# Will this change to a Trainium2 kernel pass its check?

The kernel runs 3 model parts in a row (pythia1b, helium, granmoe) on the 8 cores of one Trainium2 chip. It is written with Tile and Bass and kept as a source tree under src/, which a build step joins into one file. The check builds it, runs it in the instruction-level simulator with the race detector on, and compares the outputs with a reference. The source before the change passes.

## The change

~~~diff
--- a/src/granmoe/plan.py
+++ b/src/granmoe/plan.py
@@ -12,7 +12,7 @@
         self.angle_row = a("tail", 4992, "g_angle_row", [1, 64], BF, (0, 6))
         self.w_o = a("mlp", 36864, "g_w_o", [P, 1024], BF, (8, 10))
         self.keys = [a("hm", 3072 * j, f"g_keys{j}", [P, 24, 64], BF, (8, 9)) for j in range(3)]
-        self.v = [a("att", 5376 + 3072 * j, f"g_v{j}", [P, 24, 64], BF, (5, 10)) for j in range(3)]
+        self.v = [a("att", 5376 + 3072 * j, f"g_v{j}", [P, 24, 64], BF, (10, 10)) for j in range(3)]
         self.kt = a("early", 0, "g_kt", [P, PAIRS, KEYS], BF, (9, 10))
         self.y1 = a("small", 0, "g_y1", [P, K, ROWS], BF, (0, 11))
         self.sq = a("early", 14720, "g_sq", [P, K, ROWS], BF, (10, 10))
--- a/src/helium/norm.py
+++ b/src/helium/norm.py
@@ -2,12 +2,10 @@
 from src.common.names import ACT, ALU, AX
 from src.common.order import wait
 from src.helium.config import EPS, K, ROWS
-def gains(k, s):
-    nc, p, marks = k.nc, k.he, []
-    for j in range(2):
-        for r in range(8):
-            marks.append(k.dve.up(nc.vector.tensor_scalar_mul(p.h[j][:, r, :], k.py.y[j][:, r, :], k.col("helium_g_m", 2 * r + j))))
-        s.frees(marks[-1], k.py.y[j])
+def gains(k, s, j):
+    nc, p = k.nc, k.he
+    marks = [k.dve.up(nc.vector.tensor_scalar_mul(p.h[j][:, r, :], k.py.y[j][:, r, :], k.col("helium_g_m", 2 * r + j))) for r in range(8)]
+    s.frees(marks[-1], k.py.y[j])
     return marks
 def squares(k, s):
     nc, p = k.nc, k.he
--- a/src/helium/plan.py
+++ b/src/helium/plan.py
@@ -14,7 +14,7 @@
         self.acc = a("small", 9472, "h_acc", [P, 2, ROWS], F32, (8, 8))
         self.sums = a("small", 11008, "h_sums", [P, ROWS], BF, (8, 8))
         self.seen = a("small", 9472, "h_seen", [1, 16], BF, (10, 10))
-        self.h = [a("part", 6144 + 3072 * j, f"h{j}", [P, 8, ROWS], BF, (8, 8)) for j in range(2)]
+        self.h = [a("att", 5376 + 3072 * j, f"h{j}", [P, 8, ROWS], BF, (8, 8)) for j in range(2)]
         self.hid = [a("hid", 384 * f, f"h_hid{f}", [P, ROWS], BF, (8, 9)) for f in range(len(FF))]
         self.part = [a("part", 6144 + 3072 * j, f"h_part{j}", [P, 8, ROWS], BF, (9, 10)) for j in range(2)]
         self.recv = [a("late", 3072 * j, f"h_recv{j}", [P, 8, ROWS], BF, (9, 11)) for j in range(2)]
--- a/src/pythia1b/fold.py
+++ b/src/pythia1b/fold.py
@@ -1,12 +1,15 @@
 from src.common import evacuate, fold
 from src.common.names import ALU
+from src.common.order import wait
 from src.pythia1b.config import HALF, columns
 def tile_on_dve(k, s, half, j):
     nc, p = k.nc, k.py
     recv, out, acc = p.recv[half][j], p.own[half][j], p.acc[half]
+    wait(k.nc.vector, k.mark.get("acc"))
     done, m = fold.parts_on_dve(k, acc, recv)
     m = k.dve.up(nc.vector.tensor_tensor(out=acc[:, 0, :], in0=acc[:, 0, :], in1=acc[:, 1, :], op=ALU.add), after=m)
     there = k.dve.up(nc.vector.scalar_tensor_tensor(out=out[:], in0=acc[:, 0, :], scalar=p.bias[:, j:j + 1], in1=p.xct[:, j, columns(half)], op0=ALU.add, op1=ALU.add), after=m)
+    k.mark["acc"] = there
     s.frees(done, recv)
     s.frees(there, out, acc, p.bias, p.xct)
     return there
--- a/src/pythia1b/plan.py
+++ b/src/pythia1b/plan.py
@@ -19,10 +19,10 @@
         self.mv = a("att", 14496, "mv", [P, 2, 3], F32, (1, 2))
         self.var = a("att", 14528, "var", [P, 2, 2], F32, (1, 2))
         self.split = a("att", 14560, "split", [P, 2, 2, 3], BF, (1, 2))
-        self.mean = a("part", 6144, "mean_bc", [P, ROWS], F32, (2, 7))
-        self.root = a("part", 7680, "root_bc", [P, ROWS], F32, (2, 7))
+        self.mean = a("part", 6144, "mean_bc", [P, ROWS], F32, (2, 8))
+        self.root = a("part", 7680, "root_bc", [P, ROWS], F32, (2, 8))
         self.tmp = [a("part", 9216 + 1536 * i, f"tmp{i}", [P, ROWS], F32, (2, 2)) for i in range(2)]
-        self.pre = [a("part", 9216 + 768 * i, f"pre{i}", [P, HALF], F32, (3, 6)) for i in range(4)]
+        self.pre = [a("part", 9216 + 768 * i, f"pre{i}", [P, HALF], F32, (3, 8)) for i in range(4)]
         self.folded = a("const", 1632, "folded", [P, 14, 2], F32, (2, 6))
         self.up_bias = a("const", 1760, "up_bias", [P, FF_TILES, 2], F32, (2, 6))
         self.soft = a("const", 1536, "soft", [Q, 4, 4], F32, (3, 4))
--- a/src/pythia1b/up.py
+++ b/src/pythia1b/up.py
@@ -3,26 +3,29 @@
 from src.common.order import wait
 from src.pythia1b import norm
 from src.pythia1b.config import HALF, K, LATE, columns
-def tile(k, s, half, f):
+def product(k, s, half, f):
+    p = k.py
+    bank = k.banks.next(s)
+    first = columns(half).start
+    n = HALF + 2 if half == LATE else HALF
+    pairs = [(p.w_up[c // 4][:, c % 4, f * P:(f + 1) * P], p.hm[:, c, first:first + n]) for c in range(K)]
+    done = matmul.group(k, bank, bank.f[:, 0:n], pairs)
+    s.frees(done, p.hm, *p.w_up)
+    return bank, done
+def finish(k, s, half, f, bank, done):
     nc, p = k.nc, k.py
-    bank, pre, kept = k.banks.next(s), p.pre[f % 4], p.folded[:, 6 + f, :]
-    rows = columns(half)
-    n = HALF + 2 if half == LATE else HALF
-    pairs = [(p.w_up[c // 4][:, c % 4, f * P:(f + 1) * P], p.hm[:, c, rows.start:rows.start + n]) for c in range(K)]
-    done = matmul.group(k, bank, bank.f[:, 0:n], pairs)
-    m = None
+    pre, kept, m = p.pre[f % 4], p.folded[:, 6 + f, :], None
     if half == LATE:
         wait(nc.vector, done)
         m = k.dve.up(nc.vector.tensor_tensor(out=kept, in0=bank.f[:, HALF:HALF + 2], in1=p.up_bias[:, f, :], op=ALU.add))
         s.frees(m, p.up_bias)
-    m = norm.centre(k, bank, done, HALF, rows, pre, kept[:, 0:1], m, k.mark.get(("pre", f % 4)))
+    m = norm.centre(k, bank, done, HALF, columns(half), pre, kept[:, 0:1], m, k.mark.get(("pre", f % 4)))
     wait(nc.scalar, m)
     there = k.act.up(nc.scalar.activation(out=p.hid[half][f][:], in_=pre[:], func=ACT.Gelu_apprx_tanh, bias=kept[:, 1:2], scale=1.0))
     k.mark["hid", half, f] = k.mark["pre", f % 4] = there
     s.frees(there, p.hid[half][f], pre, p.folded)
     s.frees(m, p.mean, p.root, p.folded)
-    s.frees(done, p.hm, *p.w_up)
 def tiles(k, s, half, which):
     for f in which:
-        tile(k, s, half, f)
+        finish(k, s, half, f, *product(k, s, half, f))
 
--- a/src/schedule.py
+++ b/src/schedule.py
@@ -82,41 +82,41 @@
         wait(k.nc.vector, k.mark["hid", EARLY, 0])
         fold.tile_on_dve(k, s, LATE, 0)
         up.tiles(k, s, EARLY, (1, 2))
-    k.x.gather_tiles(p.y[0][:], p.own[LATE][0][:])
+        fold.tile_on_dve(k, s, LATE, 1)
+        up.tiles(k, s, EARLY, (3, 4))
+    for j in range(2):
+        k.x.gather_tiles(p.y[j][:], p.own[LATE][j][:])
+def helium(k):
+    p = k.py
     with Section(k) as s:
-        fold.tile(k, s, LATE, 1)
-    k.x.gather_tiles(p.y[1][:], p.own[LATE][1][:])
-    with Section(k) as s:
-        up.tiles(k, s, EARLY, (3, 4))
-        wait(k.nc.sync, k.mark["hid", EARLY, 4])
+        last = [(f, *up.product(k, s, EARLY, f)) for f in (5, 6, 7)]
+        up.finish(k, s, EARLY, *last[0])
+        wait(k.nc.sync, k.mark["hid", EARLY, 5])
         k.stream.run(s, helium_load.gate_up(k, 1))
-        up.tiles(k, s, EARLY, (5, 6, 7))
-        rows.turn(k, s, p.own[LATE], (0, 1), p.rows[LATE], p.rows[LATE][:, :, 0])
-    rows.send(k, p.late_rows, p.rows[LATE])
-def helium(k):
-    with Section(k) as s:
+        gains = helium_norm.gains(k, s, 0)
+        for one in last[1:]:
+            up.finish(k, s, EARLY, *one)
         k.nc.scalar.preload_act_table(ACT.Sqrt)
-        gains = helium_norm.gains(k, s)
+        gains += helium_norm.gains(k, s, 1)
         total = helium_norm.squares(k, s)
         first = [gate.first_products(k, s, gains), *(gate.products(k, s, f) for f in (1, 2))]
         root = helium_norm.root(k, s, total)
         for f, made in enumerate(first):
             gate.finish(k, s, f, *made, root)
+        rows.turn(k, s, p.own[LATE], (0, 1), p.rows[LATE], p.rows[LATE][:, :, 0])
         gate.tiles(k, s, (3,), root)
+    rows.send(k, p.late_rows, p.rows[LATE])
     with Section(k) as s:
         gate.tiles(k, s, (4, 5, 6), root)
         keys.pad(k, s)
         k.stream.run(s, helium_load.down(k))
+        k.stream.run(s, granmoe_load.projections(k))
         k.stream.run(s, granmoe_load.output(k))
-        k.stream.run(s, granmoe_load.cache(k, "k"))
-        k.stream.run(s, granmoe_load.projections(k))
     with Section(k) as s:
         helium_down.tiles(k, s, range(8))
     k.x.scatter_parts(k.he.recv[0][:], k.he.part[0][:])
     with Section(k) as s:
-        wait(k.nc.sync, helium_down.tiles(k, s, range(8, 12)))
-        k.stream.run(s, granmoe_load.cache(k, "v")[:2])
-        helium_down.tiles(k, s, range(12, 16))
+        helium_down.tiles(k, s, range(8, 16))
         output.zeros(k, s)
 def granmoe(k):
     p, he = k.py, k.he
@@ -129,16 +129,14 @@
         down.tiles(k, s, EARLY, EVEN[:5])
         h, squared = granmoe_norm.rows(k, s)
         wait(k.nc.sync, h)
+        for which in "kv":
+            k.stream.run(s, granmoe_load.cache(k, which))
         root = granmoe_norm.root(k, s, squared)
         there = granmoe_project.emit(k, s, h, root)
         down.tiles(k, s, EARLY, EVEN[5:])
     k.x.scatter_parts(p.recv[EARLY][0][:], p.part[EARLY][0][:])
-    out = k.outs[0]
-    rows.store(k, [ENG.SP], [(k.nc.sync, p.rows[LATE][:, :, 0], out[192:384, 0:256]),
-                            (k.nc.sync, p.late_rows[:, :, 1:8].rearrange("p t r f -> p t (r f)"), out[192:384, 256:])])
     with Section(k) as s:
         new, _ = granmoe_project.turn(k, s, there)
-        k.stream.run(s, granmoe_load.cache(k, "v")[2:])
         down.tiles(k, s, EARLY, ODD[:2])
         folded = helium_fold.tile_on_dve(k, s, 1)
         down.tiles(k, s, EARLY, ODD[2:4])
@@ -150,11 +148,15 @@
     k.x.scatter_parts(p.recv[EARLY][1][:], p.part[EARLY][1][:])
     with Section(k) as s:
         turned = keys.pairs(k, s, range(12))
+        wait(k.nc.sync, turned[5])
         there = granmoe_scores.emit(k, s, turned)
         folded = fold.tile_on_dve(k, s, EARLY, 0)
         there = granmoe_mix.turn(k, s, there)
         rows.turn(k, s, p.own[EARLY], (0,), p.rows[EARLY][0], p.rows[EARLY][0][:, :, 0], folded)
     rows.send(k, p.rows[EARLY][0], p.rows[EARLY][0])
+    out = k.outs[0]
+    rows.store(k, [ENG.SP], [(k.nc.sync, p.rows[LATE][:, :, 0], out[192:384, 0:256]),
+                            (k.nc.sync, p.late_rows[:, :, 1:8].rearrange("p t r f -> p t (r f)"), out[192:384, 256:])])
     with Section(k) as s:
         there = granmoe_mix.values(k, s, there, new)
         output.project(k, s, there)
~~~

## Review

The change moves helium tiles in memory, reorders Sections in src/schedule.py and adds a mark on acc. What is the order of Sections and transfers in the first 80 lines of src/schedule.py before the change?

~~~text
$ cat -n src/schedule.py | sed -n '1,80p'
1	from src.common import rows, setup, warm
2	from src.common.exchange import Exchange
3	from src.common.kernel import Kernel
4	from src.common.names import ACT, ENG
5	from src.common.order import Section, wait
6	from src.granmoe import keys, load as granmoe_load, mix as granmoe_mix, norm as granmoe_norm, output, project as granmoe_project
7	from src.granmoe import rotation, scores as granmoe_scores
8	from src.granmoe.plan import Plan as GranmoePlan
9	from src.helium import down as helium_down, fold as helium_fold, gate, load as helium_load, norm as helium_norm
10	from src.helium.config import LAST
11	from src.helium.plan import Plan as HeliumPlan
12	from src.pythia1b import down, fold, load, mix, norm, project, scores, tables, up
13	from src.pythia1b.config import EARLY, LATE
14	from src.pythia1b.plan import Plan as PythiaPlan
15	EVEN, ODD = range(0, 16, 2), range(1, 16, 2)
16	def run(tc, ins, outs):
17	    k = Kernel(tc, ins, outs)
18	    setup.place(k)
19	    k.py, k.he, k.gr = PythiaPlan(k), HeliumPlan(k), GranmoePlan(k)
20	    targets = [*k.py.recv[LATE], *k.py.recv[EARLY], *k.py.y, k.gr.y1, *k.he.recv, k.gr.recv, k.he.rows, *k.py.rows[EARLY]]
21	    with tc.manual_schedule():
22	        setup.early(k)
23	        first_loads(k)
24	        k.x = Exchange(k, [t[:] for t in targets] + [k.py.late_rows[:, :, :, :]], 17)
25	        first_rows(k)
26	        attention_and_late_rows(k)
27	        late_exchange(k)
28	        helium(k)
29	        granmoe(k)
30	        ends(k)
31	        k.x.close()
32	    k.arena.close()
33	def first_loads(k):
34	    with Section(k) as s:
35	        load.rows(k, s)
36	        k.nc.scalar.preload_act_table(ACT.Sqrt)
37	        k.stream.batch(s, k.small[5], load.angles(k) + granmoe_load.angles(k), k.nc.scalar)
38	        k.stream.batch(s, k.small[0], k.vectors[0].loads(), k.nc.sync)
39	        k.stream.batch(s, k.small[1], k.vectors[1].loads(), k.nc.sync)
40	        wait(k.nc.gpsimd, k.mark["x", 2])
41	        s.frees(k.pool.up(k.nc.gpsimd.memset(k.py.seen[:], 0.0)), k.py.seen)
42	def first_rows(k):
43	    load.own_columns(k)
44	    with Section(k) as s:
45	        for name, marks in zip(("w_k", "w_q", "w_v"), (k.stream.run(s, w) for w in load.projections(k))):
46	            for i, mark in enumerate(marks):
47	                k.mark[name, i] = mark
48	        k.stream.run(s, load.weights(k))
49	        vectors, more = norm.emit(k, s)
50	        project.emit(k, s, vectors, more)
51	def attention_and_late_rows(k):
52	    p = k.py
53	    with Section(k) as s:
54	        k.stream.run(s, helium_load.gate_up(k, 0))
55	        rest = scores.emit(k, s)
56	        up.tiles(k, s, LATE, (0,))
57	        project.turn_values(k, s)
58	        for one in rest:
59	            scores.divide(k, s, *one)
60	        up.tiles(k, s, LATE, (1, 2))
61	        mix.turn(k, s, LATE)
62	        up.tiles(k, s, LATE, (3,))
63	        mix.values(k, s, LATE)
64	        up.tiles(k, s, LATE, (4,))
65	        mix.turn(k, s, EARLY)
66	        up.tiles(k, s, LATE, (5,))
67	        mix.values(k, s, EARLY)
68	        up.tiles(k, s, LATE, (6, 7))
69	        s.frees(k.mark["scores"], p.q, p.k)
70	    with Section(k) as s:
71	        tables.residual(k, s)
72	        rotation.spread(k, s)
73	    rotation.emit(k)
74	    for j, which in enumerate((EVEN, ODD)):
75	        with Section(k) as s:
76	            down.tiles(k, s, LATE, which)
77	        k.x.scatter_parts(p.recv[LATE][j][:], p.part[LATE][j][:])
78	def late_exchange(k):
79	    p = k.py
80	    with Section(k) as s:
~~~

Lines 22 to 30 of src/schedule.py call the stages of the kernel in order. The change gives tiles new offsets and new last phases, which the plans declare. The helium plan is changed at h only, to att at 5376. Which tiles does this plan place in part, att, late and early, and over which phases?

~~~text
$ cat -n src/helium/plan.py | sed -n '1,40p'
1	from src.common.names import BF, F32, P
2	from src.helium.config import FF, K, PARTS, ROWS
3	class Plan:
4	    def __init__(self, k):
5	        a = k.arena.place
6	        self.w_gate = [a("early", at, f"w_gate{i}", [P, K, PARTS[i][1]], BF, (3, 8)) for i, at in enumerate((0, 32768))]
7	        self.w_up = [a("early", at, f"h_w_up{i}", [P, K, PARTS[i][1]], BF, (3, 8)) for i, at in enumerate((16384, 44544))]
8	        self.w_down = [a("mlp", 8192 * (1 + i), f"h_w_down{i}", [P, 2, 2048], BF, (8, 9)) for i in range(3)]
9	        self.w_down.append(a("mlp", 32768, "h_w_down3", [P, 1, 2048], BF, (8, 9)))
10	        self.g = [a("early", 56320 + 768 * i, f"g{i}", [P, ROWS], F32, (8, 8)) for i in range(2)]
11	        self.u = [a("early", 57856 + 768 * i, f"u{i}", [P, ROWS], F32, (8, 8)) for i in range(2)]
12	        self.root = a("early", 59392, "root", [P, ROWS], F32, (8, 8))
13	        self.sq = [a("hm", 9216 + 1536 * i, f"sq{i}", [P, 4, ROWS], BF, (8, 8)) for i in range(2)]
14	        self.acc = a("small", 9472, "h_acc", [P, 2, ROWS], F32, (8, 8))
15	        self.sums = a("small", 11008, "h_sums", [P, ROWS], BF, (8, 8))
16	        self.seen = a("small", 9472, "h_seen", [1, 16], BF, (10, 10))
17	        self.h = [a("part", 6144 + 3072 * j, f"h{j}", [P, 8, ROWS], BF, (8, 8)) for j in range(2)]
18	        self.hid = [a("hid", 384 * f, f"h_hid{f}", [P, ROWS], BF, (8, 9)) for f in range(len(FF))]
19	        self.part = [a("part", 6144 + 3072 * j, f"h_part{j}", [P, 8, ROWS], BF, (9, 10)) for j in range(2)]
20	        self.recv = [a("late", 3072 * j, f"h_recv{j}", [P, 8, ROWS], BF, (9, 11)) for j in range(2)]
21	        self.own = [a("small", 7680 + 384 * j, f"h_own{j}", [P, ROWS], BF, (10, 11)) for j in range(2)]
22	        self.rows = a("mlp", 8192, "h_rows", [96, 2, 2, 8, P], BF, (10, 11))
~~~

The plans pass a phase pair per tile, and what enforces this pair is not yet shown. Where in src is the arena with its place function and phase check defined?

~~~text
$ grep -rnE 'class |def (place|alloc|frees|close|up|turn|send|store|run|batch|next|group|wait)\b' src/common
src/common/arena.py:15:class Arena:
src/common/arena.py:26:    def close(self):
src/common/arena.py:28:    def place(self, region, at, name, shape, dtype, phases):
src/common/banks.py:2:class Bank:
src/common/banks.py:8:class Banks:
src/common/banks.py:12:    def next(self, section):
src/common/stream.py:3:class Stream:
src/common/stream.py:17:    def batch(self, s, count, loads, queue):
src/common/stream.py:22:    def run(self, s, loads):
src/common/order.py:1:class Count:
src/common/order.py:7:    def up(self, inst, after=None, by=1):
src/common/order.py:19:def wait(engine, *marks):
src/common/order.py:25:class Section:
src/common/order.py:37:    def frees(self, mark, *tensors):
src/common/setup.py:5:def place(k):
src/common/rows.py:4:def turn(k, s, own, which, rows, out, *marks):
src/common/rows.py:13:def send(k, dst, src):
src/common/rows.py:17:def store(k, engines, stores):
src/common/vectors.py:6:class Vectors:
src/common/vectors.py:23:    def turn(self, s, landed=None):
src/common/matmul.py:2:def group(k, bank, out, pairs, *marks):
src/common/exchange.py:6:class Exchange:
src/common/exchange.py:12:    def close(self):
src/common/exchange.py:14:    def send(self, dst, src, **pattern):
src/common/kernel.py:6:class Kernel:
~~~

The change extends mean, root and pre in the pythia plan to phase 8. Which tiles does this plan place, those for y, own, acc, recv, rows and late_rows among them, and where?

~~~text
$ cat -n src/pythia1b/plan.py | sed -n '1,70p'
1	from src.common.names import BF, F32, P
2	from src.pythia1b.config import FF_TILES, HALF, K, Q, ROWS
3	class Plan:
4	    def __init__(self, k):
5	        a = k.arena.place
6	        self.w_k = a("early", 0, "w_k", [P, K, 256], BF, (0, 2))
7	        self.w_q = a("early", 8192, "w_q", [P, K, 256], BF, (0, 2))
8	        self.w_v = a("early", 16384, "w_v", [P, K, 256], BF, (0, 2))
9	        self.x = [a("early", 24576 + 4096 * i, f"x{i}", [P, 2048], BF, (0, 1)) for i in range(3)]
10	        self.xt = a("early", 36864, "xt", [P, K, ROWS], BF, (1, 2))
11	        self.ha = a("early", 49152, "ha", [P, K, ROWS + 2], BF, (1, 2))
12	        self.hm = a("hm", 0, "hm", [P, K, ROWS + 2], BF, (1, 6))
13	        self.w_o = a("mlp", 0, "w_o", [P, 2, 2048], BF, (0, 10))
14	        self.w_up = [a("mlp", 8192 * (1 + i), f"w_up{i}", [P, 4, 1024], BF, (0, 6)) for i in range(4)]
15	        self.w_down = [a("mlp", 8192 * (5 + i), f"w_down{i}", [P, 2, 2048], BF, (0, 10)) for i in range(4)]
16	        self.stats = a("att", 14208, "stats", [P, 2, 4, 6], F32, (1, 2))
17	        self.sums = a("att", 14400, "sums", [P, 2], F32, (1, 2))
18	        self.junk = a("att", 5376, "junk", [P, 2048], BF, (1, 1))
19	        self.mv = a("att", 14496, "mv", [P, 2, 3], F32, (1, 2))
20	        self.var = a("att", 14528, "var", [P, 2, 2], F32, (1, 2))
21	        self.split = a("att", 14560, "split", [P, 2, 2, 3], BF, (1, 2))
22	        self.mean = a("part", 6144, "mean_bc", [P, ROWS], F32, (2, 7))
23	        self.root = a("part", 7680, "root_bc", [P, ROWS], F32, (2, 7))
24	        self.tmp = [a("part", 9216 + 1536 * i, f"tmp{i}", [P, ROWS], F32, (2, 2)) for i in range(2)]
25	        self.pre = [a("part", 9216 + 768 * i, f"pre{i}", [P, HALF], F32, (3, 6)) for i in range(4)]
26	        self.folded = a("const", 1632, "folded", [P, 14, 2], F32, (2, 6))
27	        self.up_bias = a("const", 1760, "up_bias", [P, FF_TILES, 2], F32, (2, 6))
28	        self.soft = a("const", 1536, "soft", [Q, 4, 4], F32, (3, 4))
29	        self.bias = a("const", 1600, "bias_od", [P, 2], F32, (0, 11))
30	        self.xc = a("att", 2304, "xc", [P, 3, 256], BF, (1, 6))
31	        self.angle_rows = a("att", 1536, "angle_rows", [Q, 2, P], BF, (0, 1))
32	        self.angles = a("part", 2048, "angles", [Q, 4, 4, 32], BF, (0, 2))
33	        self.xct = a("att", 0, "xct", [P, 2, ROWS], BF, (0, 11))
34	        self.cos = a("att", 3840, "cos", [64, ROWS], BF, (0, 2))
35	        self.sin = a("att", 4608, "sin", [64, ROWS], BF, (0, 2))
36	        self.k = a("att", 5376, "k", [P, 2, ROWS], BF, (2, 4))
37	        self.q = a("att", 6912, "q", [P, 2, ROWS], BF, (2, 4))
38	        self.v = a("att", 8448, "v", [P, 3, 256], BF, (2, 4))
39	        self.vt = a("part", 0, "vt", [P, 2, ROWS], BF, (2, 4))
40	        self.turn = a("att", 9984, "turn", [64, 2, ROWS], F32, (2, 2))
41	        self.p = [a("att", 9984 + 768 * i, f"p{i}", [Q, ROWS], BF, (3, 4)) for i in range(4)]
42	        self.pt = [a("att", 3840, "pt_early", [P, 2, HALF], BF, (4, 4)), a("att", 13056, "pt_late", [P, 3, HALF], BF, (4, 4))]
43	        self.mix = [a("att", 1536, "mix_early", [P, 2, HALF], BF, (4, 10)), a("att", 4608, "mix_late", [P, 2, HALF], BF, (4, 5))]
44	        self.hid = [[a("hid", 3072 * (1 - h) + 384 * f, f"hid{h}{f}", [P, HALF], BF, (4, 5) if h else (6, 10)) for f in range(FF_TILES)] for h in range(2)]
45	        self.part = [[a("part", 3072 * j, f"part{h}{j}", [P, 8, HALF], BF, (5, 6) if h else (7, 11)) for j in range(2)] for h in range(2)]
46	        self.recv = [None, [a("late", 3072 * j, f"recv1{j}", [P, 8, HALF], BF, (0, 6)) for j in range(2)]]
47	        self.recv[0] = [a(*at, f"recv0{j}", [P, 8, HALF], BF, life) for j, (at, life) in enumerate(((("att", 2304), (7, 11)), (("mlp", 24576), (10, 11))))]
48	        self.y = [a("late", 6144 + 3072 * j, f"y{j}", [P, 8, HALF], BF, (0, 10)) for j in range(2)]
49	        self.own = [[a("small", 6144 + 768 * (1 - h) + 384 * j, f"own{h}{j}", [P, HALF], BF, (5, 11)) for j in range(2)] for h in range(2)]
50	        self.seen = a("const", 1824, "seen", [1, 16], BF, (0, 1))
51	        self.acc = [a("early", 24576, "acc0", [P, 4, HALF], F32, (10, 10)), a("early", 56320, "acc1", [P, 4, HALF], F32, (6, 6))]
52	        self.rows = [[a("mlp", 16384 + 4096 * j, f"rows0{j}", [Q, 2, 8, P], BF, (10, 11)) for j in range(2)], a("small", 8448, "rows1", [Q, 2, 1, 256], BF, (6, 11))]
53	        self.late_rows = k.nc.dram_tensor("late_rows", [Q, 2, 8, 256], BF)
~~~

Old mean, root and pre lie in part at 6144 to 12288 with helium's h and h_part in the same bytes. The plans put h in att 5376 to 11520 with phase 8, and g_v in att 5376 onwards, now phase 10 only. What does place in src/common/arena.py do with the region, the offset and the phases?

~~~text
$ cat -n src/common/arena.py | sed -n '1,60p'
1	from concourse import mybir
2	from src.common.names import BF, F32
3	REGIONS = {
4	    "const": 2752,
5	    "late": 12288,
6	    "small": 12064,
7	    "mlp": 73728,
8	    "early": 61504,
9	    "hm": 12352,
10	    "att": 14592,
11	    "hid": 6144,
12	    "part": 12288,
13	    "tail": 5120,
14	}
15	class Arena:
16	    def __init__(self, nc):
17	        self.nc = nc
18	        self.base, at = (nc.sbuf_base + 31) // 32 * 32, 0
19	        self.guard = nc.sbuf_tensor("arena", [128, sum(REGIONS.values())], mybir.dt.uint8)
20	        self.guard.__enter__()
21	        self.start = {}
22	        for name, size in REGIONS.items():
23	            self.start[name] = at
24	            at += size
25	        self.placed = []
26	    def close(self):
27	        self.guard.__exit__(None, None, None)
28	    def place(self, region, at, name, shape, dtype, phases):
29	        size = {BF: 2, F32: 4}[dtype]
30	        for n in shape[1:]:
31	            size *= n
32	        assert at % 32 == 0 and at + size <= REGIONS[region], (name, at, size, REGIONS[region])
33	        lo = self.start[region] + at
34	        for other, a, b, life in self.placed:
35	            if lo < b and a < lo + size:
36	                assert phases[0] > life[1] or life[0] > phases[1], f"{name} {phases} meets {other} {life}"
37	        self.placed.append((name, lo, lo + size, phases))
38	        return self.nc.alloc_sbuf_tensor_at(name, shape, dtype, offset=self.base + lo)
~~~

Marks go through Count.up and wait in src/common/order.py, which were listed but not read. How do these order instructions on one engine and across engines?

~~~text
$ cat -n src/common/order.py | sed -n '1,60p'
1	class Count:
2	    def __init__(self, tc, name):
3	        self.name, self.sem = name, tc.alloc_semaphore(name)
4	        self.n = 0
5	        self.entry = 0
6	        self.seen = {}
7	    def up(self, inst, after=None, by=1):
8	        if after is not None and after[1] > after[0].entry:
9	            inst.wait_op(after[0].sem, after[1] - after[0].entry, "sem-ge")
10	        inst.then_inc(self.sem, by)
11	        self.n += by
12	        return self, self.n
13	def flat(marks):
14	    for mark in marks:
15	        if isinstance(mark, list):
16	            yield from flat(mark)
17	        elif mark is not None:
18	            yield mark
19	def wait(engine, *marks):
20	    for mark in flat(marks):
21	        count, value = mark
22	        if value > count.entry and value > count.seen.get(engine, 0):
23	            engine.wait_ge(count.sem, value - count.entry)
24	            count.seen[engine] = value
25	class Section:
26	    def __init__(self, k):
27	        self.k, self.done, self.last, self.constants = k, {}, {}, {}
28	    def __enter__(self):
29	        for count in self.k.counts:
30	            count.entry = count.n
31	            count.seen = {}
32	        self.guard = self.k.tc.tile_critical(done=self.done)
33	        self.guard.__enter__()
34	        self.banks = {}
35	        self.k.section = self
36	        return self
37	    def frees(self, mark, *tensors):
38	        count, value = mark
39	        assert value > count.entry, "a mark from before this section"
40	        for t in tensors:
41	            before = self.last.get((t.name, count.name))
42	            self.last[t.name, count.name] = (count, max(value, before[1] if before else 0), t)
43	    def __exit__(self, *exc):
44	        if exc[0] is None:
45	            for bank in self.banks.values():
46	                for mark in flat([bank.free]):
47	                    if mark[1] > mark[0].entry:
48	                        self.frees(mark, bank.tensor)
49	            for count, value, t in self.last.values():
50	                self.done.setdefault((count.sem, value - count.entry), []).append(t[:])
51	            for count in self.k.counts:
52	                if count.n > count.entry:
53	                    self.done.setdefault((count.sem, count.n - count.entry), [])
54	            if self.done:
55	                self.done[next(iter(self.done))].extend(t[:] for t in self.constants.values())
56	            self.k.section = None
57	        return self.guard.__exit__(*exc)
~~~

Arena lifetimes only assert on declared phases, and the new pairs do not collide; h (8,8) and g_v (10,10) share att bytes. Marks from before a section are skipped by wait. The change holds three products open before the first finish. How many PSUM banks does src/common/banks.py rotate, and what does next wait for?

~~~text
$ cat -n src/common/banks.py | sed -n '1,40p'
1	from src.common.names import BF, F32, P
2	class Bank:
3	    def __init__(self, nc, i):
4	        self.tensor = nc.alloc_psum_tensor(f"bank{i}", [P, 512], F32)
5	        self.f = self.tensor[:]
6	        self.b = self.tensor[:].bitcast(BF)
7	        self.free = None
8	class Banks:
9	    def __init__(self, nc):
10	        self.ring = [Bank(nc, i) for i in range(8)]
11	        self.turn = 0
12	    def next(self, section):
13	        bank = self.ring[self.turn % 8]
14	        self.turn += 1
15	        section.banks[bank.tensor.name] = bank
16	        return bank
~~~

The diff shows gains reading y and writing h; nothing printed so far shows what reads h. Hazards to settle include: h in att against earlier and later residents, acc1 sharing early bytes with g and u, and the three open banks. What do gains, squares and root in src/helium/norm.py touch and wait for?

~~~text
$ cat -n src/helium/norm.py | sed -n '1,60p'
1	from src.common import rms, setup
2	from src.common.names import ACT, ALU, AX
3	from src.common.order import wait
4	from src.helium.config import EPS, K, ROWS
5	def gains(k, s):
6	    nc, p, marks = k.nc, k.he, []
7	    for j in range(2):
8	        for r in range(8):
9	            marks.append(k.dve.up(nc.vector.tensor_scalar_mul(p.h[j][:, r, :], k.py.y[j][:, r, :], k.col("helium_g_m", 2 * r + j))))
10	        s.frees(marks[-1], k.py.y[j])
11	    return marks
12	def squares(k, s):
13	    nc, p = k.nc, k.he
14	    read, total = [None, None], None
15	    for c in range(4):
16	        j, r = divmod(4 * c, 8)
17	        wait(nc.scalar, read[c % 2])
18	        there = k.act.up(nc.scalar.activation(out=p.sq[c % 2][:], in_=k.py.y[j][:, r:r + 4, :], func=ACT.Square))
19	        s.frees(there, k.py.y[j])
20	        wait(nc.vector, there, total)
21	        part = p.acc[:, min(c, 1), :]
22	        read[c % 2] = k.dve.up(nc.vector.tensor_reduce(out=part, in_=p.sq[c % 2][:].rearrange("p r t -> p t r"), axis=AX.X, op=ALU.add))
23	        if c:
24	            out = p.acc[:, 0, :] if c < 3 else p.sums[:]
25	            total = k.dve.up(nc.vector.tensor_tensor(out=out, in0=p.acc[:, 0, :], in1=part, op=ALU.add), after=read[c % 2])
26	    s.frees(total, *p.sq, p.acc)
27	    return total
28	def root(k, s, total):
29	    p = k.he
30	    bank = k.banks.next(s)
31	    done = rms.add_squares(k, bank.f[:, 0:ROWS], [p.sums[:]], True, True, bank.free, total)
32	    s.frees(done, p.sums)
33	    there = rms.inverse_root(k, bank, done, bank.f[:, 0:ROWS], p.root[:], 128 * K, setup.eps_column(k, EPS), ACT.Silu)
34	    s.frees(there, p.root)
35	    return there
~~~

acc1 lies in early at 56320, where the helium plan puts g and u in phase 8. How does src/pythia1b/fold.py use acc, and on which engines?

~~~text
$ cat -n src/pythia1b/fold.py | sed -n '1,50p'
1	from src.common import evacuate, fold
2	from src.common.names import ALU
3	from src.pythia1b.config import HALF, columns
4	def tile_on_dve(k, s, half, j):
5	    nc, p = k.nc, k.py
6	    recv, out, acc = p.recv[half][j], p.own[half][j], p.acc[half]
7	    done, m = fold.parts_on_dve(k, acc, recv)
8	    m = k.dve.up(nc.vector.tensor_tensor(out=acc[:, 0, :], in0=acc[:, 0, :], in1=acc[:, 1, :], op=ALU.add), after=m)
9	    there = k.dve.up(nc.vector.scalar_tensor_tensor(out=out[:], in0=acc[:, 0, :], scalar=p.bias[:, j:j + 1], in1=p.xct[:, j, columns(half)], op0=ALU.add, op1=ALU.add), after=m)
10	    s.frees(done, recv)
11	    s.frees(there, out, acc, p.bias, p.xct)
12	    return there
13	def tile(k, s, half, j):
14	    p = k.py
15	    bank = k.banks.next(s)
16	    recv, out = p.recv[half][j], p.own[half][j]
17	    done = fold.parts(k, bank, bank.f[:, 0:HALF], [recv[:, r, :] for r in range(8)])
18	    there = evacuate.add_tensor(k, bank, done, out[:], bank.f[:, 0:HALF], p.xct[:, j, columns(half)], p.bias[:, j:j + 1])
19	    s.frees(done, recv)
20	    s.frees(there, out, p.bias, p.xct)
21	    return there
~~~

squares writes sq with Activation at hm 9216 while the moved products 5 to 7 now read hm in that same section; the Activation order after finish of tile 7 has to cover it. The helium gate is the reader of h by its name in src/schedule.py, but its lines were not printed. What do the lines of src/helium/gate.py read, wait for and free?

~~~text
$ grep -rnE . src/helium/gate.py
1:from src.common.names import ACT, ALU, P
2:from src.common.order import wait
3:from src.helium.config import FF, K, ROWS
4:ORDER = [2 * r + j for j in range(2) for r in range(8)]
5:def step(k, w, f, out, i):
6:    nc, p, n, c = k.nc, k.he, FF[f], ORDER[i]
7:    weights = w[f // 4][:, c, f % 4 * P:f % 4 * P + n]
8:    return nc.tensor.matmul(out, lhsT=weights, rhs=p.h[c % 2][:, c // 2, :], start=i == 0, stop=i == K - 1)
9:def products(k, s, f):
10:    nc, p, n = k.nc, k.he, FF[f]
11:    bank = k.banks.next(s)
12:    wait(nc.tensor, bank.free)
13:    outs = [bank.f[0:n, 0:ROWS], bank.f[0:n, ROWS:2 * ROWS]]
14:    for w, out in zip((p.w_gate, p.w_up), outs):
15:        for i in range(K):
16:            inst = step(k, w, f, out, i)
17:    done = k.pe.up(inst)
18:    s.frees(done, p.w_gate[f // 4], p.w_up[f // 4], *p.h)
19:    return (bank, bank), outs, done
20:def first_products(k, s, gains):
21:    nc, p = k.nc, k.he
22:    banks = [k.banks.next(s) for _ in range(2)]
23:    wait(nc.tensor, *(bank.free for bank in banks))
24:    outs = [bank.f[:, 0:ROWS] for bank in banks]
25:    for i in range(K):
26:        wait(nc.tensor, gains[i])
27:        for w, out in zip((p.w_gate, p.w_up), outs):
28:            inst = step(k, w, 0, out, i)
29:    return banks, outs, k.pe.up(inst)
30:def finish(k, s, f, banks, outs, done, root):
31:    nc, p, n = k.nc, k.he, FF[f]
32:    g, u = p.g[f % 2], p.u[f % 2]
33:    wait(nc.vector, done, root, k.mark.get(("g", f % 2)))
34:    banks[0].free = k.dve.up(nc.vector.tensor_tensor(out=g[0:n], in0=outs[0], in1=p.root[0:n], op=ALU.mult))
35:    wait(nc.scalar, banks[0].free)
36:    b = k.act.up(nc.scalar.activation(out=g[0:n], in_=g[0:n], func=ACT.Silu))
37:    banks[1].free = k.dve.up(nc.vector.tensor_tensor(out=u[0:n], in0=outs[1], in1=p.root[0:n], op=ALU.mult))
38:    wait(nc.vector, b, banks[1].free)
39:    there = k.dve.up(nc.vector.tensor_tensor(out=p.hid[f][0:n], in0=g[0:n], in1=u[0:n], op=ALU.mult))
40:    k.mark["g", f % 2] = there
(45 lines in all)
~~~

finish calls norm.centre with the pre mark, and the product was split from it. What do the lines of src/pythia1b/norm.py do in centre with the bank, mean, root and pre?

~~~text
$ grep -rnE '(def centre|def |wait\(|bank\.free|p\.mean|p\.root|after=)' src/pythia1b/norm.py
5:def statistics(k, i):
9:    return k.dve.up(nc.vector.bn_aggr(out=p.var[:, i, :], in_=p.stats[:, i]), after=m)
10:def statistics_on_act(k, s):
14:    m = k.act.up(act.activation(out=p.mv[:, 1, 2:3], in_=p.sums[:, 0:1], func=ACT.Copy, scale=-1.0 / 2048), after=m)
15:    m = k.act.up(act.activation(out=p.junk[:], in_=p.x[2][:], func=ACT.Square, bias=p.mv[:, 1, 2:3], scale=1.0, accum_out=p.sums[:, 1:2]), after=m)
18:def turn(k, s, i, h, reader):
25:    s.frees(bank.free, p.xt)
27:def emit(k, s):
39:                more = k.dve.up(dve.tensor_copy(out=t[:, :, ROWS:], in_=cols), after=vectors)
44:def root(k, s, first, last):
47:    wait(nc.scalar, first)
49:    rooted = k.act.up(nc.scalar.activation(out=p.mv[:, 0, 2:3], in_=p.sums[:, 1:2], func=ACT.Sqrt, bias=eps, scale=1.0 / 2048), after=last)
51:    k.dve.up(nc.vector.tensor_scalar_mul(p.mv[:, 1, 0:2], p.var[:, :, 0], -1.0), after=first)
52:    m = k.dve.up(nc.vector.reciprocal(out=p.mv[:, 0, :], in_=p.mv[:, 0, :]), after=rooted)
53:    m = k.dve.up(nc.vector.tensor_copy(out=p.split[:, :, 0, :], in_=p.mv[:]), after=m)
54:    m = k.dve.up(nc.vector.tensor_tensor(out=p.split[:, :, 1, :], in0=p.mv[:], in1=p.split[:, :, 0, :], op=ALU.subtract), after=m)
57:def spread(k, s, m):
60:    for v, out, engine in ((1, p.mean, nc.scalar), (0, p.root, nc.scalar)):
62:        wait(nc.tensor, bank.free, m)
72:def centre(k, bank, done, n, rows, tmp, weight, *marks):
74:    wait(nc.vector, done, *marks)
75:    bank.free = m = k.dve.up(nc.vector.scalar_tensor_tensor(out=tmp[:, 0:n], in0=p.mean[:, rows], scalar=weight, in1=bank.f[:, 0:n], op0=ALU.mult, op1=ALU.add))
76:    return k.dve.up(nc.vector.tensor_tensor(out=tmp[:, 0:n], in0=tmp[:, 0:n], in1=p.root[:, rows], op=ALU.mult), after=m)
~~~

product relies on matmul.group to wait for the bank, which no printed line showed. What does src/common/matmul.py wait for and mark?

~~~text
$ grep -rnE . src/common/matmul.py
1:from src.common.order import wait
2:def group(k, bank, out, pairs, *marks):
3:    nc = k.nc
4:    wait(nc.tensor, bank.free, *marks)
5:    last = len(pairs) - 1
6:    for i, (left, right) in enumerate(pairs):
7:        inst = nc.tensor.matmul(out, lhsT=left, rhs=right, start=i == 0, stop=i == last)
8:    return k.pe.up(inst)
~~~

The overlaps, waits and banks that were followed are ordered. Does the check on the changed kernel agree with a pass?

## Verdict

1. The change splits up.tile, runs EARLY products 5 to 7 in the helium section, moves h to att 5376, folds LATE twice on acc1, gathers the k and v cache loads in the second granmoe section with down tiles, and delays the late store.
2. Placement: h ends at 5376 + 2 * 3072 = 11520 and lives in phase 8, g_v in phase 10; mean, root and pre end at 8, h_part starts at 9. The arena assertions hold. gate.py line 18 frees h.
3. hm and sq now meet inside one section. Squares on Activation follow finish of tile 7; it waits for centre, which waits for product 7 (norm.py lines 72 to 76). This weighs most and is closed.
4. acc1: the second fold waits for the mark of the first fold's last instruction.
5. Banks: three open products, then 2 + 1 + 1 banks and one for root fill 8.
6. Open: the internals of the collective and helium_fold were not read; they are weighed as likely unaffected.

Forecast: passes.

## The check

~~~text
tile_stack_pythia1b_helium_granmoe.py: 49 modules, 1501 lines
Relative error of output 0 in the simulator: 3.685e-03
Relative error of output 1 in the simulator: 4.546e-03
Relative error of output 2 in the simulator: 4.608e-03
1 passed
~~~

## What the pass rests on

The changed kernel passed with relative errors of 3.685e-03, 4.546e-03 and 4.608e-03. The overlap of hm and sq in one section weighed most in the trace. Does the check still pass when the squares are issued before tiles 6 and 7 are finished?

hm fills hm from 0 and sq starts at hm 9216, and both are used in the first helium section, inside whose body Tile puts no wait between two instructions. The order on Activation guards the reuse: the squares follow finish of tile 7, whose Gelu waits for centre, which waits for product 7. With the squares issued right after finish of tile 5 and the first gains, Activation has met product 5 at most. It then writes sq while nothing orders the reads of hm by products 6 and 7, so the kernel should fail with a data race.

~~~diff
--- a/src/schedule.py
+++ b/src/schedule.py
@@ -94,11 +94,11 @@
         wait(k.nc.sync, k.mark["hid", EARLY, 5])
         k.stream.run(s, helium_load.gate_up(k, 1))
         gains = helium_norm.gains(k, s, 0)
+        total = helium_norm.squares(k, s)
         for one in last[1:]:
             up.finish(k, s, EARLY, *one)
         k.nc.scalar.preload_act_table(ACT.Sqrt)
         gains += helium_norm.gains(k, s, 1)
-        total = helium_norm.squares(k, s)
         first = [gate.first_products(k, s, gains), *(gate.products(k, s, f) for f in (1, 2))]
         root = helium_norm.root(k, s, total)
         for f, made in enumerate(first):
~~~

Data race: the race detector should report RaceCondition between the Activation write of sq0 or sq1 in hm and a tensor engine read of hm by product 6 or 7 in the first helium section.

~~~text
tile_stack_pythia1b_helium_granmoe.py: 49 modules, 1501 lines
E   concourse.bass_interp.WorkerRaceCondition: Worker process crashed during simulation: 1 (exit code 1), 2 (exit code 1), 6 (exit code 1), 7 (exit code 1), 8 (exit code 1)
E   Worker 1 raised bass_rust.RaceCondition: Single-core race (core 0)
E   WRITE(timed_kernel/sq0_207) without proper synchronization with prior op READ(timed_kernel/hm_111) which is PE instruction #667, but this WRITE is only synchronized with PE instructions through #638.
E   Prior Instruction I-1592 :  PE Matmult out=[dt.float32@bank3_set:[[512, 128], [1, 192]]] in=[dt.bfloat16@timed_kernel/hm_111_set+4632:[[6176, 128], [1, 192]], dt.bfloat16@timed_kernel/w_up3_116_set+896:[[4096, 128], [1, 128]]] start_tensor_calc=False stop_tensor_calc=False tile_size=(128, 128) tile_position=(0, 0)  layer=timed_kernel
E   Current Instruction I-1614 : ACT Activation wait:S[DMAHOSTGEN3_88]>=16 out=[dt.bfloat16@timed_kernel/sq0_207_set:[[768, 128], [1, 768]]] in=[dt.bfloat16@timed_kernel/y0_182_set:[[1536, 128], [1, 768]], 0, 1, 0] func=ActivationFunctionType.Square  update:S[act]++1 layer=timed_kernel
E   Prior READ AP: PhysicalAccessPattern(ap=[[6176, 128], [1, 192]], offset=4632, dtype=dt.bfloat16, dynamic_ap_info=None, memref='timed_kernel/hm_111', memsetref='timed_kernel/hm_111_set', shape_register=None, bass_ap=None)
E   Current WRITE AP: PhysicalAccessPattern(ap=[[768, 128], [1, 768]], offset=0, dtype=dt.bfloat16, dynamic_ap_info=None, memref='timed_kernel/sq0_207', memsetref='timed_kernel/sq0_207_set', shape_register=None, bass_ap=None)
E   Shadow view of prior READ:1017
E   Shadow view of current WRITE:1092
E   Prior Instruction Traceback:
E     File "test_sim_stack_pythia1b_helium_granmoe.py", line 1161, in test_tile_stack_pythia1b_helium_granmoe
E       _rtest()
E     File "test_sim_stack_pythia1b_helium_granmoe.py", line 867, in test_tile_stack_pythia1b_helium_granmoe
E       _ret = tile_stack_pythia1b_helium_granmoe_kernel(tc, ins, outs)
E     File "src/main.py:15, in tile_stack_pythia1b_helium_granmoe_kernel
E       schedule__run(tc, ins, outs)
E     File "src/schedule.py:28, in schedule__run
E       schedule__helium(k)
E     File "src/schedule.py:92, in schedule__helium
E       last = [(f, *pythia1b_up__product(k, s, pythia1b_config__EARLY, f)) for f in (5, 6, 7)]
E     File "src/pythia1b/up.py:12, in pythia1b_up__product
E       done = common_matmul__group(k, bank, bank.f[:, 0:n], pairs)
E     File "src/common/matmul.py:7, in common_matmul__group
E       inst = nc.tensor.matmul(out, lhsT=left, rhs=right, start=i == 0, stop=i == last)
E   Current Instruction Traceback:
E     File "test_sim_stack_pythia1b_helium_granmoe.py", line 1161, in test_tile_stack_pythia1b_helium_granmoe
E       _rtest()
E     File "test_sim_stack_pythia1b_helium_granmoe.py", line 867, in test_tile_stack_pythia1b_helium_granmoe
E       _ret = tile_stack_pythia1b_helium_granmoe_kernel(tc, ins, outs)
E     File "src/main.py:15, in tile_stack_pythia1b_helium_granmoe_kernel
E       schedule__run(tc, ins, outs)
E     File "src/schedule.py:28, in schedule__run
E       schedule__helium(k)
E     File "src/schedule.py:97, in schedule__helium
E       total = helium_norm__squares(k, s)
E     File "src/helium/norm.py:16, in helium_norm__squares
E       there = k.act.up(nc.scalar.activation(out=p.sq[c % 2][:], in_=k.py.y[j][:, r:r + 4, :], func=common_names__ACT.Square))
E   caused by RuntimeError: in instruction I-1614: OpDebugInfo(OpDebugInfoData { op_name: None, tensorizer_id: None, filename: Some("tile_stack_pythia1b_helium_granmoe.py"), lineno: Some(904), bass_funcname: Some("helium_norm__squares"), kernel_name: Some("test_tile_stack_pythia1b_helium_granmoe:timed_kernel"), 
E   (The other workers' errors are in this exception's `raised`, and on stderr.)
1 failed
~~~

## Why

In the first helium section of the changed src/schedule.py, EARLY products 5 to 7 read hm, and squares in src/helium/norm.py writes sq, placed from byte 9216 of the same region. In the passing version, Activation issues the squares after the Gelu of tile 7. That Gelu waits for the mark of norm.centre, which waits for product 7. The altered version issued the squares before tiles 6 and 7 were finished and failed with RaceCondition: the write of sq0 was synchronized with PE instructions through #638, while #667 read hm. The runs do not isolate the other parts of the change. To carry away: the kernel held with the squares issued after the Gelu of EARLY tile 7, as in the source before, and failed with them issued before the Gelus of tiles 6 and 7.

Read before the verdict: src/schedule.py:1-80, src/helium/plan.py:1-40, src/pythia1b/plan.py:1-70, src/common/arena.py:1-60, src/common/order.py:1-60, src/common/banks.py:1-40, src/helium/norm.py:1-60, src/pythia1b/fold.py:1-50.
